# Will this change to a Trainium2 kernel pass its check?

The kernel runs 3 model parts in a row (sdxl, openelm, qwen317) on the 8 cores of one Trainium2 chip. It is written with Tile and Bass and kept as a source tree under src/, which a build step joins into one file. The check builds it, runs it in the instruction-level simulator with the race detector on, and compares the outputs with a reference. The source before the change passes.

## The change

~~~diff
--- a/src/common/fold.py
+++ b/src/common/fold.py
@@ -4,17 +4,17 @@
 EPS_LN, EPS_RMS = 1e-5, 1e-6
 def halves(ap):
     return ap.rearrange("p (a n) -> p a n", a=2)
-def project(s, pair, lhs, w, steps, resid=None):
-    pe, t = s.pe, s.k.t
-    if resid is not None:
-        for b in range(2):
-            pe.eng.matmul(pair[:, b, 0:320], t["identf"][:, :], resid[:, 320 * b:320 * b + 320], start=True, stop=False)
+def start_from(s, pair, resid):
+    for b in range(2):
+        s.pe.eng.matmul(pair[:, b, 0:320], s.k.t["identf"][:, :], resid[:, 320 * b:320 * b + 320], start=True, stop=False)
+def project(s, pair, lhs, w, steps, first=True):
+    pe = s.pe
     for i in steps:
         for b in range(2):
             for c in range(2):
                 col = 640 * c + 320 * b
                 inst = pe.eng.matmul(pair[64 * c:64 * c + 64, b, 0:320], lhs(i), w(i)[:, col:col + 320],
-                                     start=resid is None and i == steps[0], stop=i == steps[-1])
+                                     start=first and i == steps[0], stop=i == steps[-1])
     return pe.did(inst)
 def layer_norm(s, pair, n, gain, bias, xg, xn, st, small, spare):
     k, pe, act, dve = s.k, s.pe, s.act, s.dve
--- a/src/main.py
+++ b/src/main.py
@@ -21,41 +21,42 @@
     for table in (consts.REGIONS, s_plan.REGIONS, e_plan.REGIONS, q_plan.REGIONS):
         t.place_all(table)
     stream = Stream(k, s_loads.loads(k) | e_loads.loads(k) | q_loads.loads(k))
-    stream.go("x", "qkv", "mem", "wo", "wcq")
-    setup.load_first(k)
-    with section(k, "constants") as s:
-        consts.make(s)
-    qkv.run(k)
-    qkv.exchange(k)
-    setup.load(k, tables.small_loads(k))
-    attn.run(k)
-    attn.exchange(k)
-    cross_kv.run(k)
-    cross_kv.exchange(k)
-    stream.go("wco", "gate", "up", hold=["mixR", "ckR", "cvR"])
-    rows.run(k)
-    stream.go("e_wo")
-    ffn.gather(k)
-    stream.go("down", "e_qkv", "e_up", "e_down", hold=["h3Ra", "h3Rb"])
-    ffn.run(k)
-    ffn.exchange(k)
-    hand_over.finish(k)
-    stream.go("q_down", "q_gate0", hold=["rsR"])
-    hand_over.send_out(k)
-    hand_over.run(k)
-    e_qkv.exchange(k)
-    stream.go("q_gate1", "q_up0", hold=["kvR"])
-    hand_over.store_out(k)
-    e_attn.run(k)
-    e_ffn.gather(k)
-    stream.go("q_up1", hold=["e_hR"])
-    e_ffn.run(k)
-    e_ffn.exchange(k)
-    q_intake.run(k)
-    q_ffn.gather(k)
-    q_intake.send_out(k)
-    q_intake.store_out(k)
-    q_ffn.run(k)
-    q_ffn.exchange(k)
-    q_ffn.finish(k)
+    with tc.manual_schedule():
+        stream.go("x", "qkv", "mem", "wo", "wcq")
+        setup.load_first(k)
+        with section(k, "constants") as s:
+            consts.make(s)
+        qkv.run(k)
+        qkv.exchange(k)
+        setup.load(k, tables.small_loads(k))
+        attn.run(k)
+        attn.exchange(k)
+        cross_kv.run(k)
+        cross_kv.exchange(k)
+        stream.go("wco", "gate", "up", hold=["mixR", "ckR", "cvR"])
+        rows.run(k)
+        stream.go("e_wo")
+        ffn.gather(k)
+        stream.go("down", "e_qkv", "e_up", "e_down", hold=["h3Ra", "h3Rb"])
+        ffn.run(k)
+        ffn.exchange(k)
+        hand_over.finish(k)
+        stream.go("q_down", "q_gate0", hold=["rsR"])
+        hand_over.send_out(k)
+        hand_over.run(k)
+        e_qkv.exchange(k)
+        stream.go("q_gate1", "q_up0", hold=["kvR"])
+        hand_over.store_out(k)
+        e_attn.run(k)
+        e_ffn.gather(k)
+        stream.go("q_up1", hold=["e_hR"])
+        e_ffn.run(k)
+        e_ffn.exchange(k)
+        q_intake.run(k)
+        q_ffn.gather(k)
+        q_intake.send_out(k)
+        q_intake.store_out(k)
+        q_ffn.run(k)
+        q_ffn.exchange(k)
+        q_ffn.finish(k)
 
--- a/src/sdxl/cross.py
+++ b/src/sdxl/cross.py
@@ -1,5 +1,5 @@
 from src.common.arena import BF16
-from src.common.fold import halves, project
+from src.common.fold import halves, project, start_from
 from src.common.kernel import Act, Alu, AX
 from src.common.warm import warm
 GROUPS = ((0, 4), (4, 4), (8, 2))
@@ -37,15 +37,49 @@
     pe.wait(act, a)
     dve.wait(pe, pe.did(inst))
     return dve.did(dve.eng.tensor_copy(t["ckT"][:, 8:10, :], view(0)[:, 0:2, :]))
-def attend(s, q):
+def attend(s, q, kept):
     k, t, pe, act, dve = s.k, s.k.t, s.pe, s.act, s.dve
     st = t["stc"]
     nmax, tot, inv = st[:, 0:10], st[:, 10:20], st[:, 20:30]
     banks = [k.pair[0][:, 0, :], k.pair[0][:, 1, :], k.pair[1][:, 0, :]]
     turned_in = [k.pair[2][:, 0, :], k.pair[2][:, 1, :], k.pair[1][:, 1, :]]
     cv = t["cvR"][:].rearrange("p r f -> p (r f)")
-    exps, normed = {}, {}
-    scored = []
+    scored, exps = [], []
+    def softmax(g):
+        b0, n = GROUPS[g]
+        ps, m = scored[g]
+        dve.wait(pe, m)
+        m = dve.did(dve.eng.tensor_reduce(out=nmax[:, b0:b0 + n], in_=ps[:, 0:n, :], axis=AX.X, op=Alu.max, negate=True))
+        act.wait(dve, m)
+        for b in range(b0, b0 + n):
+            m = act.did(act.eng.activation(t["cP"][:, b, :], ps[:, b - b0, :], Act.Exp, bias=nmax[:, b:b + 1], accum_out=tot[:, b:b + 1]))
+        exps.append(m)
+    def turn(g):
+        b0, n = GROUPS[g]
+        dve.wait(act, exps[g])
+        dve.wait(dve, dve.did(dve.eng.reciprocal(inv[:, b0:b0 + n], tot[:, b0:b0 + n])))
+        for b in range(b0, b0 + n):
+            m = dve.did(dve.eng.tensor_scalar(out=t["cP"][:, b, :], in0=t["cP"][:, b, :], scalar1=inv[:, b:b + 1], scalar2=None, op0=Alu.mult))
+        pt = turned_in[g].bitcast(BF16).rearrange("p (b n) -> p b n", b=8)
+        pe.wait(dve, m)
+        for b in range(n):
+            inst = pe.eng.transpose(pt[:, b, :], t["cP"][:, b0 + b, :], t["ident"][:, :])
+        dve.wait(pe, pe.did(inst))
+        return dve.did(dve.eng.tensor_copy(t["cPT"][:, b0:b0 + n, :], pt[:, 0:n, :]))
+    def mix(g, put):
+        b0, n = GROUPS[g]
+        pe.wait(dve, put)
+        mp = k.pair[3][:, g // 2, :].rearrange("p (b n) -> p b n", b=8)
+        lo = b0 - 8 * (g // 2)
+        for b in range(n):
+            for p in range(2):
+                i = b0 + b
+                inst = pe.eng.matmul(mp[64 * p:64 * p + 64, lo + b, :], cv[:, 128 * i + 64 * p:128 * i + 64 * p + 64], t["cPT"][:, i, 64 * p:64 * p + 64], start=True, stop=True)
+        m = pe.did(inst)
+        if g:
+            a, b, src = ((0, 8, mp[:, 0:8, :]), (8, 10, mp[:, 0:2, :]))[g - 1]
+            act.wait(pe, m)
+            pe.wait(act, act.did(act.eng.copy(t["cmT"][:, a:b, :], src)))
     for (b0, n), bank in zip(GROUPS, banks):
         ps = bank.rearrange("p (b n) -> p b n", b=4)
         pe.wait(dve, q if b0 == 8 else q - 1)
@@ -54,38 +88,19 @@
                 rows = slice(64 * p, 64 * p + 64)
                 inst = pe.eng.matmul(ps[rows, b, :], t["cqT"][rows, b0 + b, :], t["ckT"][rows, b0 + b, :], start=True, stop=True)
         scored.append((ps, pe.did(inst)))
-    warm(s, 8, 3, 1)
-    for g, (b0, n) in enumerate(GROUPS):
-        ps, m = scored[g]
-        dve.wait(pe, m)
-        m = dve.did(dve.eng.tensor_reduce(out=nmax[:, b0:b0 + n], in_=ps[:, 0:n, :], axis=AX.X, op=Alu.max, negate=True))
-        act.wait(dve, m)
-        for b in range(b0, b0 + n):
-            exps[g] = act.did(act.eng.activation(t["cP"][:, b, :], ps[:, b - b0, :], Act.Exp, bias=nmax[:, b:b + 1], accum_out=tot[:, b:b + 1]))
-    for g, (b0, n) in enumerate(GROUPS):
-        dve.wait(act, exps[g])
-        dve.wait(dve, dve.did(dve.eng.reciprocal(inv[:, b0:b0 + n], tot[:, b0:b0 + n])))
-        for b in range(b0, b0 + n):
-            normed = dve.did(dve.eng.tensor_scalar(out=t["cP"][:, b, :], in0=t["cP"][:, b, :], scalar1=inv[:, b:b + 1], scalar2=None, op0=Alu.mult))
-        pt = turned_in[g].bitcast(BF16).rearrange("p (b n) -> p b n", b=8)
-        pe.wait(dve, normed)
-        for b in range(n):
-            inst = pe.eng.transpose(pt[:, b, :], t["cP"][:, b0 + b, :], t["ident"][:, :])
-        m = pe.did(inst)
-        lane, out = (act, dve, act)[g], t["cPT"][:, b0:b0 + n, :]
-        lane.wait(pe, m)
-        m = lane.did(lane.eng.tensor_copy(out, pt[:, 0:n, :]) if lane is dve else lane.eng.copy(out, pt[:, 0:n, :]))
-        pe.wait(lane, m)
-        mp = k.pair[3][:, g // 2, :].rearrange("p (b n) -> p b n", b=8)
-        lo = b0 - 8 * (g // 2)
-        for b in range(n):
-            for p in range(2):
-                i = b0 + b
-                inst = pe.eng.matmul(mp[64 * p:64 * p + 64, lo + b, :], cv[:, 128 * i + 64 * p:128 * i + 64 * p + 64], t["cPT"][:, i, 64 * p:64 * p + 64], start=True, stop=True)
-        m = pe.did(inst)
-        if g:
-            lane, a, b, src = ((act, 0, 8, mp[:, 0:8, :]), (dve, 8, 10, mp[:, 0:2, :]))[g - 1]
-            lane.wait(pe, m)
-            m = lane.did(lane.eng.copy(t["cmT"][:, a:b, :], src) if lane is act else lane.eng.tensor_copy(t["cmT"][:, a:b, :], src))
-            pe.wait(lane, m)
+    warm(s, 6, 3, 1)
+    softmax(0)
+    softmax(1)
+    softmax(2)
+    put = turn(0)
+    warm(s, 2, 3, 1)
+    mix(0, put)
+    put = turn(1)
+    pe.wait(act, exps[1])
+    pe.wait(dve, kept)
+    start_from(s, k.pair[0], t["resid"])
+    mix(1, put)
+    put = turn(2)
+    warm(s, 1, 3, 1)
+    mix(2, put)
 
--- a/src/sdxl/rows.py
+++ b/src/sdxl/rows.py
@@ -1,8 +1,7 @@
 from src.common.consts import turn_vectors
-from src.common.fold import halves, layer_norm, project, turn
+from src.common.fold import halves, layer_norm, project, start_from, turn
 from src.common.kernel import Alu
 from src.common.order import section
-from src.common.warm import warm
 from src.sdxl import cross, cross_kv
 def keep(s, pair, i):
     t, dve = s.k.t, s.dve
@@ -15,17 +14,16 @@
     t = k.t
     with section(k, "rows") as s:
         copy = turn_vectors(s, 1, k.pair[3][:, 1, :])
-        warm(s, 12, 3, 0)
         parts = lambda i: 64 if i % 3 == 2 else 128
+        start_from(s, k.pair[0], t["resid"])
         n = project(s, k.pair[0], lambda i: t["mixR"][0:parts(i), i % 3, 64 * (i // 3):64 * (i // 3) + 64],
-                    lambda i: t["s_wo"][0:parts(i), i, :], range(12), resid=t["resid"])
+                    lambda i: t["s_wo"][0:parts(i), i, :], range(12), first=False)
         s.ready(s.pe, n, t["s_wo"])
         n, kept = norm(s, n, 0, t["c_xn"], t["h2T"])
         copied = copy()
         q = cross.queries(s, n, copied)
-        cross.attend(s, q)
-        s.pe.wait(s.dve, kept)
-        n = project(s, k.pair[0], lambda i: t["cmT"][:, i, :], lambda i: t["s_wco"][:, i, :], range(10), resid=t["resid"])
+        cross.attend(s, q, kept)
+        n = project(s, k.pair[0], lambda i: t["cmT"][:, i, :], lambda i: t["s_wco"][:, i, :], range(10), first=False)
         n, kept = norm(s, n, 1, t["f_xn"], t["h3S"])
         s.ready(s.dve, n, t["h3S"])
         s.finished(s.pe, *(t[x] for x in ("mixR", "resid", "identf", "ident", "pair2", "h2T", "s_wco", "ckR", "cq", "cqT", "ckT",
~~~

## Review

The diff moves the residual matmuls into start_from and calls it inside cross.attend on k.pair[0], after softmax reads of that pair. This look opens src/sdxl/cross.py from its head. Which engines read or write k.pair[0] before attend, and what do the return values of queries mean for the waits q and q - 1?

~~~text
$ cat -n src/sdxl/cross.py | sed -n '1,60p'
1	from src.common.arena import BF16
2	from src.common.fold import halves, project
3	from src.common.kernel import Act, Alu, AX
4	from src.common.warm import warm
5	GROUPS = ((0, 4), (4, 4), (8, 2))
6	def queries(s, n, free):
7	    k, t, pe, act, dve = s.k, s.k.t, s.pe, s.act, s.dve
8	    p = k.pair[2]
9	    pe.wait(dve, n)
10	    n = project(s, p, lambda i: t["h2T"][:, i, :], lambda i: t["s_wcq"][:, i, :], range(10))
11	    s.ready(pe, n, t["s_wcq"])
12	    cq = halves(t["cq"][:])
13	    act.wait(pe, n)
14	    a = act.did(act.eng.activation(cq[:, 0, :], p[:, 0, 0:320], Act.Copy, scale=0.125))
15	    dve.wait(pe, n)
16	    d = dve.did(dve.eng.tensor_scalar(out=cq[:, 1, :], in0=p[:, 1, 0:320], scalar1=0.125, scalar2=None, op0=Alu.mult))
17	    ck = t["ckR"][:].rearrange("p r f -> p (r f)")
18	    view = lambda b: k.pair[3][:, b, :].bitcast(BF16).rearrange("p (k n) -> p k n", k=8)
19	    pe.wait(dve, free)
20	    for i in range(8):
21	        inst = pe.eng.transpose(view(1)[:, i, :], ck[:, 128 * i:128 * i + 128], t["ident"][:, :])
22	    m = pe.did(inst)
23	    ps = k.pair[3][:, 0, :].bitcast(BF16)[:, 0:640].rearrange("p (j n) -> p j n", j=5)
24	    pe.wait(act, a)
25	    for j in range(5):
26	        if j == 2:
27	            pe.wait(dve, d)
28	        inst = pe.eng.transpose(ps[:, j, :], t["cq"][:, 128 * j:128 * j + 128], t["ident"][:, :])
29	    n = pe.did(inst)
30	    act.wait(pe, m)
31	    a = act.did(act.eng.copy(t["ckT"][:, 0:8, :], view(1)))
32	    dve.wait(pe, n)
33	    d = dve.did(dve.eng.tensor_copy(t["cqT"][:].rearrange("p (c j) n -> p j c n", c=2), ps.rearrange("p j (c n) -> p j c n", c=2)))
34	    pe.wait(dve, d)
35	    for i in range(2):
36	        inst = pe.eng.transpose(view(0)[:, i, :], ck[:, 1024 + 128 * i:1152 + 128 * i], t["ident"][:, :])
37	    pe.wait(act, a)
38	    dve.wait(pe, pe.did(inst))
39	    return dve.did(dve.eng.tensor_copy(t["ckT"][:, 8:10, :], view(0)[:, 0:2, :]))
40	def attend(s, q):
41	    k, t, pe, act, dve = s.k, s.k.t, s.pe, s.act, s.dve
42	    st = t["stc"]
43	    nmax, tot, inv = st[:, 0:10], st[:, 10:20], st[:, 20:30]
44	    banks = [k.pair[0][:, 0, :], k.pair[0][:, 1, :], k.pair[1][:, 0, :]]
45	    turned_in = [k.pair[2][:, 0, :], k.pair[2][:, 1, :], k.pair[1][:, 1, :]]
46	    cv = t["cvR"][:].rearrange("p r f -> p (r f)")
47	    exps, normed = {}, {}
48	    scored = []
49	    for (b0, n), bank in zip(GROUPS, banks):
50	        ps = bank.rearrange("p (b n) -> p b n", b=4)
51	        pe.wait(dve, q if b0 == 8 else q - 1)
52	        for b in range(n):
53	            for p in range(2):
54	                rows = slice(64 * p, 64 * p + 64)
55	                inst = pe.eng.matmul(ps[rows, b, :], t["cqT"][rows, b0 + b, :], t["ckT"][rows, b0 + b, :], start=True, stop=True)
56	        scored.append((ps, pe.did(inst)))
57	    warm(s, 8, 3, 1)
58	    for g, (b0, n) in enumerate(GROUPS):
59	        ps, m = scored[g]
60	        dve.wait(pe, m)
~~~

Lines 44 and 49-56 put scores of groups 0 and 1 in the two halves of k.pair[0] and group 2 in k.pair[1] half 0; line 39 returns the last DVE count as q. The diff adds warm(s, 2, 3, 1) and warm(s, 1, 3, 1) between turn and mix, and pair[3] is the mix target. Which bank and region does warm, imported at cross.py line 4, write?

~~~text
$ cat -n src/common/warm.py | sed -n '1,30p'
1	def warm(s, n, pair, b):
2	    ident = s.k.t["ident"]
3	    moving = ident[:, :].unsqueeze(1).broadcast_to([128, 4, 128])
4	    for _ in range(n):
5	        s.pe.eng.matmul(s.k.pair[pair][:, b, :], ident[:, :], moving, start=True, stop=True)
~~~

Line 5 of warm.py shows warm fills the whole given bank of k.pair, so the added warms fill pair[3] bank 1, on the PE, ahead of mix(2) which writes that bank. The diff replaces the resid argument of project by a flag first, and puts main's calls from the first stream.go on in manual_schedule. Where else are project, resid, warm, cP, cPT, cmT, stc and manual_schedule used in src?

~~~text
$ grep -rnE 'project\(|resid\b|warm\(|"(cP|cPT|cmT|stc|identf|cqT|ckT)"|manual_schedule|priority|def (wait|did)' src
src/sdxl/intake.py:4:    pool.did(pool.eng.tensor_tensor(out=t["resid"][:], in0=t["xr"][:], in1=t["bias3"][:, 0, :], op=Alu.add))
src/sdxl/intake.py:5:    s.finished(pool, t["xr"], t["bias3"], t["resid"])
src/sdxl/cross.py:10:    n = project(s, p, lambda i: t["h2T"][:, i, :], lambda i: t["s_wcq"][:, i, :], range(10))
src/sdxl/cross.py:31:    a = act.did(act.eng.copy(t["ckT"][:, 0:8, :], view(1)))
src/sdxl/cross.py:33:    d = dve.did(dve.eng.tensor_copy(t["cqT"][:].rearrange("p (c j) n -> p j c n", c=2), ps.rearrange("p j (c n) -> p j c n", c=2)))
src/sdxl/cross.py:39:    return dve.did(dve.eng.tensor_copy(t["ckT"][:, 8:10, :], view(0)[:, 0:2, :]))
src/sdxl/cross.py:42:    st = t["stc"]
src/sdxl/cross.py:55:                inst = pe.eng.matmul(ps[rows, b, :], t["cqT"][rows, b0 + b, :], t["ckT"][rows, b0 + b, :], start=True, stop=True)
src/sdxl/cross.py:57:    warm(s, 8, 3, 1)
src/sdxl/cross.py:64:            exps[g] = act.did(act.eng.activation(t["cP"][:, b, :], ps[:, b - b0, :], Act.Exp, bias=nmax[:, b:b + 1], accum_out=tot[:, b:b + 1]))
src/sdxl/cross.py:69:            normed = dve.did(dve.eng.tensor_scalar(out=t["cP"][:, b, :], in0=t["cP"][:, b, :], scalar1=inv[:, b:b + 1], scalar2=None, op0=Alu.mult))
src/sdxl/cross.py:73:            inst = pe.eng.transpose(pt[:, b, :], t["cP"][:, b0 + b, :], t["ident"][:, :])
src/sdxl/cross.py:75:        lane, out = (act, dve, act)[g], t["cPT"][:, b0:b0 + n, :]
src/sdxl/cross.py:84:                inst = pe.eng.matmul(mp[64 * p:64 * p + 64, lo + b, :], cv[:, 128 * i + 64 * p:128 * i + 64 * p + 64], t["cPT"][:, i, 64 * p:64 * p + 64], start=True, stop=True)
src/sdxl/cross.py:89:            m = lane.did(lane.eng.copy(t["cmT"][:, a:b, :], src) if lane is act else lane.eng.tensor_copy(t["cmT"][:, a:b, :], src))
src/sdxl/attn.py:79:            warm(s, 1, 3, 1)
src/sdxl/rows.py:9:    return dve.did(dve.eng.tensor_tensor(out=halves(t["resid"][:]), in0=pair[:, :, 0:320], in1=halves(t["bias3"][:, i, :]), op=Alu.add))
src/sdxl/rows.py:18:        warm(s, 12, 3, 0)
src/sdxl/rows.py:20:        n = project(s, k.pair[0], lambda i: t["mixR"][0:parts(i), i % 3, 64 * (i // 3):64 * (i // 3) + 64],
src/sdxl/rows.py:21:                    lambda i: t["s_wo"][0:parts(i), i, :], range(12), resid=t["resid"])
src/sdxl/rows.py:28:        n = project(s, k.pair[0], lambda i: t["cmT"][:, i, :], lambda i: t["s_wco"][:, i, :], range(10), resid=t["resid"])
src/sdxl/rows.py:31:        s.finished(s.pe, *(t[x] for x in ("mixR", "resid", "identf", "ident", "pair2", "h2T", "s_wco", "ckR", "cq", "cqT", "ckT",
src/sdxl/rows.py:32:                                          "cvR", "cP", "cPT", "cmT", "c_xn", "f_xn", "stl", "vstage1")), *k.pair)
src/sdxl/rows.py:33:        s.finished(s.act, *(t[x] for x in ("cq", "stl", "epsc", "stc", "cP", "cPT", "cmT")))
src/sdxl/rows.py:34:        s.finished(s.dve, *(t[x] for x in ("resid", "bias3", "norm4", "xg", "vecs1", "h2T", "cq", "cqT", "ckT", "stc", "stl", "cP", "cPT", "cmT", "c_xn", "f_xn")), *k.pair)
src/sdxl/plan.py:15:    ("resid", 133376, [128, 640], F32, "setup", "end"),
src/sdxl/plan.py:44:    ("ckT", 179712, [128, 10, 128], BF16, "s_rows", "s_rows"),
src/sdxl/plan.py:48:    ("cqT", 186112, [128, 10, 64], BF16, "s_rows", "s_rows"),
src/sdxl/plan.py:49:    ("cmT", 187392, [128, 10, 64], BF16, "s_rows", "s_rows"),
src/sdxl/plan.py:50:    ("cP", 194560, [128, 10, 128], BF16, "s_rows", "s_rows"),
src/sdxl/plan.py:51:    ("cPT", 197120, [128, 10, 128], BF16, "s_rows", "s_rows"),
src/sdxl/plan.py:52:    ("stc", 132864, [128, 32], F32, "s_rows", "s_rows"),
src/sdxl/ffn.py:62:        warm(s, 18, 3, 1)
src/sdxl/ffn.py:81:        pe.eng.matmul(p[:, b, 0:320], t["identf"][:, :], t["resid"][:, 320 * b:320 * b + 320], start=True, stop=False)
src/sdxl/qkv.py:25:        warm(s, 4, 3, 0)
src/sdxl/ln1.py:49:    warm(s, 10, 3, 0)
src/qwen317/intake.py:23:        dve.did(dve.eng.tensor_copy(t["resid"][:, 0:512], ps))
src/qwen317/intake.py:24:        s.finished(pe, *(t[x] for x in ("e_rsR", "identf", "ident", "permE", "pair4", "resid", "y1", "q_xn", "ste")), *k.pair[0:3])
src/qwen317/intake.py:26:        s.finished(dve, *(t[x] for x in ("q_xn", "ste", "resid")), *k.pair[0:3])
src/qwen317/ffn.py:63:        warm(s, 10, 3, 1)
(67 lines in all)
~~~

The grep shows resid is written in rows.py line 9 by the DVE in keep, and the diff places pe.wait(dve, kept) ahead of start_from, which reads resid inside attend; 27 of 67 hits were not printed. This look follows those rows.py hits. What is kept, and does each tile have its finished entry under the new engine split?

~~~text
$ cat -n src/sdxl/rows.py | sed -n '1,36p'
1	from src.common.consts import turn_vectors
2	from src.common.fold import halves, layer_norm, project, turn
3	from src.common.kernel import Alu
4	from src.common.order import section
5	from src.common.warm import warm
6	from src.sdxl import cross, cross_kv
7	def keep(s, pair, i):
8	    t, dve = s.k.t, s.dve
9	    return dve.did(dve.eng.tensor_tensor(out=halves(t["resid"][:]), in0=pair[:, :, 0:320], in1=halves(t["bias3"][:, i, :]), op=Alu.add))
10	def norm(s, n, i, xn, out):
11	    k, t = s.k, s.k.t
12	    n = layer_norm(s, k.pair[0], n, t["norm4"][:, 2 * i, :], t["norm4"][:, 2 * i + 1, :], t["xg"], xn, t["stl"], k.pair[1][:, 0, :], (3, 0))
13	    return turn(s, xn, n, out, k.pair[1][:, 1, :]), keep(s, k.pair[0], 1 + i)
14	def run(k):
15	    t = k.t
16	    with section(k, "rows") as s:
17	        copy = turn_vectors(s, 1, k.pair[3][:, 1, :])
18	        warm(s, 12, 3, 0)
19	        parts = lambda i: 64 if i % 3 == 2 else 128
20	        n = project(s, k.pair[0], lambda i: t["mixR"][0:parts(i), i % 3, 64 * (i // 3):64 * (i // 3) + 64],
21	                    lambda i: t["s_wo"][0:parts(i), i, :], range(12), resid=t["resid"])
22	        s.ready(s.pe, n, t["s_wo"])
23	        n, kept = norm(s, n, 0, t["c_xn"], t["h2T"])
24	        copied = copy()
25	        q = cross.queries(s, n, copied)
26	        cross.attend(s, q)
27	        s.pe.wait(s.dve, kept)
28	        n = project(s, k.pair[0], lambda i: t["cmT"][:, i, :], lambda i: t["s_wco"][:, i, :], range(10), resid=t["resid"])
29	        n, kept = norm(s, n, 1, t["f_xn"], t["h3S"])
30	        s.ready(s.dve, n, t["h3S"])
31	        s.finished(s.pe, *(t[x] for x in ("mixR", "resid", "identf", "ident", "pair2", "h2T", "s_wco", "ckR", "cq", "cqT", "ckT",
32	                                          "cvR", "cP", "cPT", "cmT", "c_xn", "f_xn", "stl", "vstage1")), *k.pair)
33	        s.finished(s.act, *(t[x] for x in ("cq", "stl", "epsc", "stc", "cP", "cPT", "cmT")))
34	        s.finished(s.dve, *(t[x] for x in ("resid", "bias3", "norm4", "xg", "vecs1", "h2T", "cq", "cqT", "ckT", "stc", "stl", "cP", "cPT", "cmT", "c_xn", "f_xn")), *k.pair)
~~~

The diff edits project in src/common/fold.py, and cross.py line 2 imports halves and project from it. What do project, layer_norm and turn read and write in PSUM, and which DVE count does layer_norm wait on or return?

~~~text
$ cat -n src/common/fold.py | sed -n '1,60p'
1	from src.common.arena import BF16
2	from src.common.kernel import Act, Alu
3	from src.common.warm import warm
4	EPS_LN, EPS_RMS = 1e-5, 1e-6
5	def halves(ap):
6	    return ap.rearrange("p (a n) -> p a n", a=2)
7	def project(s, pair, lhs, w, steps, resid=None):
8	    pe, t = s.pe, s.k.t
9	    if resid is not None:
10	        for b in range(2):
11	            pe.eng.matmul(pair[:, b, 0:320], t["identf"][:, :], resid[:, 320 * b:320 * b + 320], start=True, stop=False)
12	    for i in steps:
13	        for b in range(2):
14	            for c in range(2):
15	                col = 640 * c + 320 * b
16	                inst = pe.eng.matmul(pair[64 * c:64 * c + 64, b, 0:320], lhs(i), w(i)[:, col:col + 320],
17	                                     start=resid is None and i == steps[0], stop=i == steps[-1])
18	    return pe.did(inst)
19	def layer_norm(s, pair, n, gain, bias, xg, xn, st, small, spare):
20	    k, pe, act, dve = s.k, s.pe, s.act, s.dve
21	    bn, mom, tot = st[:, 0:12].rearrange("p (a b) -> p a b", b=6), st[:, 12:14], st[:, 14:18]
22	    warm(s, 5, *spare)
23	    dve.wait(pe, n)
24	    for b in range(2):
25	        m = dve.did(dve.eng.bn_stats(out=bn[:, b, :], in_=pair[:, b, 0:320]))
26	    dve.wait(dve, m)
27	    dve.wait(dve, dve.did(dve.eng.bn_aggr(out=mom, in_=bn)))
28	    m = dve.did(dve.eng.scalar_tensor_tensor(out=mom[:, 1:2], in0=mom[:, 0:1], scalar=mom[:, 0:1], in1=mom[:, 1:2], op0=Alu.mult, op1=Alu.add))
29	    pe.wait(dve, m)
30	    m = pe.did(pe.eng.matmul(small[:, 0:2], k.t["pair2"][:, :], mom, start=True, stop=True))
31	    warm(s, 6, *spare)
32	    dve.wait(pe, m)
33	    dve.wait(dve, dve.did(dve.eng.tensor_copy(tot[:, 0:2], small[:, 0:2])))
34	    m = dve.did(dve.eng.scalar_tensor_tensor(out=tot[:, 2:3], in0=tot[:, 0:1], scalar=tot[:, 0:1], in1=tot[:, 1:2], op0=Alu.mult, op1=Alu.subtract))
35	    act.wait(dve, m)
36	    r = tot[:, 3:4]
37	    act.wait(act, act.did(act.eng.activation(r, tot[:, 2:3], Act.Ln, scale=-1.0, bias=k.eps[EPS_LN])))
38	    a = act.did(act.eng.activation(r, r, Act.Exp, scale=-0.5))
39	    dve.wait(dve, dve.did(dve.eng.scalar_tensor_tensor(out=halves(xg[:]), in0=pair[:, :, 0:320], scalar=tot[:, 0:1], in1=halves(gain), op0=Alu.subtract, op1=Alu.mult)))
40	    dve.wait(act, a)
41	    return dve.did(dve.eng.scalar_tensor_tensor(out=xn[:], in0=xg[:], scalar=r, in1=bias, op0=Alu.mult, op1=Alu.add))
42	def turn(s, xn, n, out, bank):
43	    k, pe, dve = s.k, s.pe, s.dve
44	    ps = bank.bitcast(BF16)[:, 0:640].rearrange("p (j n) -> p j n", j=5)
45	    pe.wait(dve, n)
46	    for j in range(5):
47	        inst = pe.eng.transpose(ps[:, j, :], xn[:, 128 * j:128 * j + 128], k.t["ident"][:, :])
48	    dve.wait(pe, pe.did(inst))
49	    return dve.did(dve.eng.tensor_copy(out[:].rearrange("p (c j) n -> p j c n", c=2), ps.rearrange("p j (c n) -> p j c n", c=2)))
~~~

rows.py line 13 runs keep after layer_norm and turn, so kept is a DVE count taken before queries; fold.py line 22 warms pair[3] bank 0 through spare. Whether finished entries must match engines was not shown. From the diff's with tc.manual_schedule(), where do the libraries define it, and which refusals or orders hang on it?

~~~text
$ grep -rnE 'manual_schedule|_manual|schedule_mode' lib/concourse
(library or docs, not printed)
~~~

The diff wraps main.py's calls from the first stream.go on, and rows.py lines 16 and 30-34 use section, ready and finished. In src/common, where are section, ready, finished, wait, did and the pairs defined, and is any scheduling context already opened there?

~~~text
$ grep -rnE 'manual_schedule|def |tc\.|tile_critical|wait_op|\.pair\b' src/common
src/common/quarter.py:4:def pick(s, ps, y, lanes, pieces):
src/common/quarter.py:8:def rms_turn(s, ps, n, xn, st, small, bank):
src/common/warm.py:1:def warm(s, n, pair, b):
src/common/warm.py:5:        s.pe.eng.matmul(s.k.pair[pair][:, b, :], ident[:, :], moving, start=True, stop=True)
src/common/outputs.py:3:def clear(s, *buffers):
src/common/outputs.py:7:def to_rank_zero(k, name, dst, src):
src/common/outputs.py:8:    with k.tc.collective(replica_groups=ALL, shared_outs=[dst[:]], sems=1, stream=name) as cc:
src/common/arena.py:6:    def __init__(self, nc, steps):
src/common/arena.py:10:        self.pair = [nc.alloc_psum_tensor(f"pair{i}", [128, 2, 512], F32) for i in range(4)]
src/common/arena.py:11:    def place(self, name, offset, shape, dtype, first, last):
src/common/arena.py:23:    def place_all(self, table):
src/common/arena.py:26:    def __getitem__(self, name):
src/common/banks.py:2:    def __init__(self, s, order=range(8)):
src/common/banks.py:4:    def take(self):
src/common/banks.py:9:        return q, self.s.k.pair[q // 2][:, q % 2, :]
src/common/banks.py:10:    def read(self, q, lane, n):
src/common/peers.py:4:def arms(k):
src/common/peers.py:5:    for arm in k.tc.SwitchCoreId([mybir.EngineType.Pool], n=ARMS):
src/common/peers.py:7:def route(arm, rank, to):
src/common/stream.py:2:def tiles(w, p=128):
src/common/stream.py:4:def runs(w, groups, tiles):
src/common/stream.py:7:    def __init__(self, k, loads):
src/common/stream.py:9:        self.sems = [k.tc.alloc_semaphore(f"stream{i}") for i in range(RING)]
src/common/stream.py:10:    def issue(self, done, steps):
src/common/stream.py:22:    def go(self, *steps, hold=()):
src/common/stream.py:24:        with k.tc.tile_critical(name="stream_" + steps[0], done=done):
src/common/order.py:3:    def __init__(self, name, eng, sem):
src/common/order.py:6:    def start(self):
src/common/order.py:8:    def did(self, inst):
src/common/order.py:12:    def wait(self, lane, n=None):
src/common/order.py:18:    def __init__(self, k, done):
src/common/order.py:23:    def ready(self, lane, n, *tensors):
src/common/order.py:25:    def finished(self, lane, *tensors):
src/common/order.py:27:    def close(self):
src/common/order.py:31:def section(k, name):
src/common/order.py:33:    with k.tc.tile_critical(name=name, done=done):
src/common/setup.py:3:def own_rows(k):
src/common/setup.py:11:def burst(k, name, eng, loads, hold=()):
src/common/setup.py:12:    sem = k.tc.alloc_semaphore(name)
src/common/setup.py:14:    with k.tc.tile_critical(name=name, done={(sem, 16 * len(loads)): [t[:] for t in tensors.values()]}):
(68 lines in all)
~~~

The grep found manual_schedule at tile_rust.pyi line 667, and no opener of it in the printed 40 of 68 src/common hits; section is in order.py line 31 and opens tile_critical. This look follows that to order.py. How do wait, did, ready and finished count, and does a tile missing its last engine's entry matter?

~~~text
$ cat -n src/common/order.py | sed -n '1,45p'
1	from contextlib import contextmanager
2	class Lane:
3	    def __init__(self, name, eng, sem):
4	        self.name, self.eng, self.sem = name, eng, sem
5	        self.start()
6	    def start(self):
7	        self.n, self.seen = 0, {}
8	    def did(self, inst):
9	        inst.then_inc(self.sem, 1)
10	        self.n += 1
11	        return self.n
12	    def wait(self, lane, n=None):
13	        n = lane.n if n is None else n
14	        if self.seen.get(lane.name, 0) < n:
15	            self.eng.wait_ge(lane.sem, n)
16	            self.seen[lane.name] = n
17	class Section:
18	    def __init__(self, k, done):
19	        self.k, self.done, self.last = k, done, []
20	        self.pe, self.act, self.dve, self.pool = (k.lanes[n] for n in ("pe", "act", "dve", "pool"))
21	        for lane in k.lanes.values():
22	            lane.start()
23	    def ready(self, lane, n, *tensors):
24	        self.done.setdefault((lane.sem, n), []).extend(t[:] for t in tensors)
25	    def finished(self, lane, *tensors):
26	        self.last.append((lane, tensors))
27	    def close(self):
28	        for lane, tensors in self.last:
29	            self.ready(lane, lane.n, *tensors)
30	@contextmanager
31	def section(k, name):
32	    done = {}
33	    with k.tc.tile_critical(name=name, done=done):
34	        s = Section(k, done)
35	        yield s
36	        s.close()
~~~

Order.py lines 8-16 count each did on its lane and skip a wait already seen, and line 33 runs a section in one tile_critical; lines 25-29 attach each finished tile to the lane's last count. This look follows tile_rust.pyi line 667. Does manual_schedule keep emission order per engine, and does it refuse tile_critical, collectives or core switches inside?

~~~text
$ cat -n lib/concourse/tile_rust.pyi | sed -n '655,720p'
(library or docs, not printed)
~~~

Lines 667-669 of tile_rust.pyi give the signature of manual_schedule, with an optional engine set. Following the diff's manual_schedule and order.py line 33's tile_critical with done, what do the pages in docs state about program order, sections inside it, and tensors named in done?

~~~text
$ grep -rnE 'manual_schedule|manual schedule|program order|emission order|done=|accumulation group|start=True' docs
(library or docs, not printed)
~~~

Among the hits of the docs grep, 02-tile.md line 184 says that inside the region listed engines, or all engines if none are listed, issue in written order while Tile still adds the data waits. Lines 135-160 and 184 of 02-tile.md bear on the wrap. What does a region refuse, and when can section entry block an engine?

~~~text
$ cat -n docs/trainium-docs/programming-models/02-tile.md | sed -n '132,200p'
(library or docs, not printed)
~~~

02-tile.md lines 182-184 show the region fixes written order on each listed engine, or on every engine without engines=, and itself adds no waits; by line 153, in a section with done each body instruction gets waits for previous work on what it touches, and code after it that relies on how the body used a listed tile waits for the listed value. Following the diff's stream.go lines with hold: which engine issues these loads, and which waits stand ahead on it?

~~~text
$ cat -n src/common/stream.py | sed -n '1,45p'
1	RING = 6
2	def tiles(w, p=128):
3	    return w.rearrange("(k p) n -> p k n", p=p)
4	def runs(w, groups, tiles):
5	    return w.rearrange("(g p j) n -> p g j n", g=groups, j=tiles)
6	class Stream:
7	    def __init__(self, k, loads):
8	        self.k, self.loads, self.i = k, loads, 0
9	        self.sems = [k.tc.alloc_semaphore(f"stream{i}") for i in range(RING)]
10	    def issue(self, done, steps):
11	        sp, counts = self.k.sp, [0] * RING
12	        for step in steps:
13	            for tensor, part, source in self.loads[step]:
14	                r = self.i % RING
15	                if counts[r]:
16	                    sp.wait_ge(self.sems[r], counts[r])
17	                sp.dma_start(out=part, in_=source).then_inc(self.sems[r], 16)
18	                counts[r] += 16
19	                done.setdefault((self.sems[r], counts[r]), []).append(tensor[:])
20	                self.i += 1
21	        return self.sems[r], counts[r]
22	    def go(self, *steps, hold=()):
23	        k, done = self.k, {}
24	        with k.tc.tile_critical(name="stream_" + steps[0], done=done):
25	            for name in hold:
26	                k.sp.keepalive_nop([k.sp.lower_ap(k.t[name][:])])
27	            last = self.issue(done, steps)
28	            done[last].extend(k.t[name][:] for name in hold)
~~~

Stream.py lines 10-28 put the loads on k.sp, behind a keepalive for each held tile, with an explicit wait before a load whose ring semaphore was already used in the same call; the data waits come from Tile. That shows no SP wait on later written work in stream.go, but main.py's collectives and most of its sections were not read, so a block there stays open. What does the check report for the changed kernel?

## Verdict

1. The change fixes issue order, moves the second residual matmuls into attend, copies cPT on DVE and cmT on ACT, and moves or drops warms.
2. Bank overwrite: start_from overwrites scores in pair[0] (cross.py 44). The DVE maximum precedes the ACT exponentials; pe.wait(act, exps[1]) covers both groups because ACT is in order. Closed.
3. resid: keep (rows.py 9) writes it on DVE at count kept; the PE's earlier wait in attend for the later count q covers it before the read. Closed.
4. Accumulation: start_from opens both banks over 128 partitions and 320 columns, as fold.py 9-11 did. Until project continues with start=False, PE writes go to pair[3] and, by transposes, pair[1] half 1. Neither is pair[0]. Closed.
5. Warms: warm.py 5 fills pair[3] half 1. ckT's copy from there (cross.py 31) is awaited at line 37; mix(2) writes it after the last warm. Groups 0 and 1 use half 0. Closed.
6. Lanes: pe.wait(dve, put) covers cPT, and the PE wait on ACT in mix covers cmT before project. Rows.py 31-34 still lists both tiles on PE, ACT and DVE. Closed.
7. Order: 02-tile.md 184 keeps data waits under the region. Stream.py 10-28 names held tiles on SP and waits there for a ring semaphore used again in the same call. Weightiest, and open: collectives and Pool arms in written order were not read; a block or refusal there is less likely than a pass.

Forecast: passes.

## The check

~~~text
tile_stack_sdxl_openelm_qwen317.py: 36 modules, 1474 lines
Relative error of output 0 in the simulator: 4.828e-03
Relative error of output 1 in the simulator: 6.177e-03
Relative error of output 2 in the simulator: 7.318e-03
1 passed
~~~

## What the pass rests on

The check passed with relative errors of at most 7.318e-03, so the block left open did not occur. The pending break puts start_from ahead of turn(1) and drops the ACT wait from the diff's hunk of cross.py. From the settled name RaceCondition, does the library raise it on missing order alone, or only on overlapping times?

~~~text
$ grep -rnE 'RaceCondition|race_detect|race detector' lib/concourse
(library or docs, not printed)
~~~

src/ now holds the changed kernel, and the diff's hunk of src/sdxl/cross.py puts start_from after turn(1) and two PE waits. How do the lines of attend read as they stand now, and which wait already reaches the PE through turn(1) before start_from?

~~~text
$ cat -n src/sdxl/cross.py | sed -n '40,108p'
40	def attend(s, q, kept):
41	    k, t, pe, act, dve = s.k, s.k.t, s.pe, s.act, s.dve
42	    st = t["stc"]
43	    nmax, tot, inv = st[:, 0:10], st[:, 10:20], st[:, 20:30]
44	    banks = [k.pair[0][:, 0, :], k.pair[0][:, 1, :], k.pair[1][:, 0, :]]
45	    turned_in = [k.pair[2][:, 0, :], k.pair[2][:, 1, :], k.pair[1][:, 1, :]]
46	    cv = t["cvR"][:].rearrange("p r f -> p (r f)")
47	    scored, exps = [], []
48	    def softmax(g):
49	        b0, n = GROUPS[g]
50	        ps, m = scored[g]
51	        dve.wait(pe, m)
52	        m = dve.did(dve.eng.tensor_reduce(out=nmax[:, b0:b0 + n], in_=ps[:, 0:n, :], axis=AX.X, op=Alu.max, negate=True))
53	        act.wait(dve, m)
54	        for b in range(b0, b0 + n):
55	            m = act.did(act.eng.activation(t["cP"][:, b, :], ps[:, b - b0, :], Act.Exp, bias=nmax[:, b:b + 1], accum_out=tot[:, b:b + 1]))
56	        exps.append(m)
57	    def turn(g):
58	        b0, n = GROUPS[g]
59	        dve.wait(act, exps[g])
60	        dve.wait(dve, dve.did(dve.eng.reciprocal(inv[:, b0:b0 + n], tot[:, b0:b0 + n])))
61	        for b in range(b0, b0 + n):
62	            m = dve.did(dve.eng.tensor_scalar(out=t["cP"][:, b, :], in0=t["cP"][:, b, :], scalar1=inv[:, b:b + 1], scalar2=None, op0=Alu.mult))
63	        pt = turned_in[g].bitcast(BF16).rearrange("p (b n) -> p b n", b=8)
64	        pe.wait(dve, m)
65	        for b in range(n):
66	            inst = pe.eng.transpose(pt[:, b, :], t["cP"][:, b0 + b, :], t["ident"][:, :])
67	        dve.wait(pe, pe.did(inst))
68	        return dve.did(dve.eng.tensor_copy(t["cPT"][:, b0:b0 + n, :], pt[:, 0:n, :]))
69	    def mix(g, put):
70	        b0, n = GROUPS[g]
71	        pe.wait(dve, put)
72	        mp = k.pair[3][:, g // 2, :].rearrange("p (b n) -> p b n", b=8)
73	        lo = b0 - 8 * (g // 2)
74	        for b in range(n):
75	            for p in range(2):
76	                i = b0 + b
77	                inst = pe.eng.matmul(mp[64 * p:64 * p + 64, lo + b, :], cv[:, 128 * i + 64 * p:128 * i + 64 * p + 64], t["cPT"][:, i, 64 * p:64 * p + 64], start=True, stop=True)
78	        m = pe.did(inst)
79	        if g:
80	            a, b, src = ((0, 8, mp[:, 0:8, :]), (8, 10, mp[:, 0:2, :]))[g - 1]
81	            act.wait(pe, m)
82	            pe.wait(act, act.did(act.eng.copy(t["cmT"][:, a:b, :], src)))
83	    for (b0, n), bank in zip(GROUPS, banks):
84	        ps = bank.rearrange("p (b n) -> p b n", b=4)
85	        pe.wait(dve, q if b0 == 8 else q - 1)
86	        for b in range(n):
87	            for p in range(2):
88	                rows = slice(64 * p, 64 * p + 64)
89	                inst = pe.eng.matmul(ps[rows, b, :], t["cqT"][rows, b0 + b, :], t["ckT"][rows, b0 + b, :], start=True, stop=True)
90	        scored.append((ps, pe.did(inst)))
91	    warm(s, 6, 3, 1)
92	    softmax(0)
93	    softmax(1)
94	    softmax(2)
95	    put = turn(0)
96	    warm(s, 2, 3, 1)
97	    mix(0, put)
98	    put = turn(1)
99	    pe.wait(act, exps[1])
100	    pe.wait(dve, kept)
101	    start_from(s, k.pair[0], t["resid"])
102	    mix(1, put)
103	    put = turn(2)
104	    warm(s, 1, 3, 1)
105	    mix(2, put)
~~~

The grep placed RaceCondition at race_detector.pyi line 41 and PsumBankConflict at line 44. Cross.py lines 59 and 64 give the PE the ACT order of exps[1] through turn(1), besides line 99. Does race_detector.pyi say whether a PE write over an ACT read needs overlapping times to be reported?

~~~text
$ cat -n lib/concourse/race_detector.pyi | sed -n '1,75p'
(library or docs, not printed)
~~~

Race_detector.pyi lines 44-49 answer by order: if two engines use the same bank of PSUM in the same quadrant of 32 partitions and no order holds between their accesses, that is a conflict, for reads too and whether or not the bytes overlap. In cross.py line 95's turn(0) orders only exps[0], while lines 59 and 64 in turn(1) order exps[1], doubling line 99. With start_from ahead of turn(1) and without line 99, is ACT's read of pair[0] half 1 left unordered?

Lines 98 and 99 of cross.py place start_from behind ACT's exponentials of group 1, which read pair[0] half 1. Line 99 alone is redundant, since turn(1) makes DVE wait for exps[1] and the PE wait for DVE, so both guards go: start_from moves ahead of turn(1) and line 99 is dropped. The PE then knows exps[0] through put of turn(0), and DVE's maxima, but not exps[1]. Its residual matmul into half 1 may overwrite scores still being read, a PSUM bank conflict between PE and ACT.

~~~diff
--- a/src/sdxl/cross.py
+++ b/src/sdxl/cross.py
@@ -95,10 +95,9 @@
     put = turn(0)
     warm(s, 2, 3, 1)
     mix(0, put)
-    put = turn(1)
-    pe.wait(act, exps[1])
     pe.wait(dve, kept)
     start_from(s, k.pair[0], t["resid"])
+    put = turn(1)
     mix(1, put)
     put = turn(2)
     warm(s, 1, 3, 1)
~~~

The build succeeds, and the run stops with a data race, likely PsumBankConflict, between the PE's residual matmul in fold.py and ACT's exponential in cross.py line 55, on pair0 half 1.

~~~text
tile_stack_sdxl_openelm_qwen317.py: 36 modules, 1473 lines
E   concourse.bass_interp.WorkerRaceCondition: Worker process crashed during simulation: 1 (exit code 1), 2 (exit code 1), 3 (exit code 1), 4 (exit code 1), 5 (exit code 1), 6 (exit code 1), 7 (exit code 1), 8 (exit code 1)
E   Worker 1 raised bass_rust.PsumBankConflict: PSUM bank conflict (core 0): PE WRITE(pair0) and the earlier Activation READ(pair0) both use PSUM bank 1, partitions 0-31, and nothing orders them: the earlier instruction is Activation instruction #47 and engine PE is only synchronized with Activation instructions through #43. Two engines may not access one 2048-byte PSUM bank within the same 32-partition quadrant at the same time, reads included and whether or not their bytes overlap (here partitions 0-127 on Activation and 0-127 on PE): the bank is one single-ported RAM per partition and the hardware does not arbitrate. On trn2 the NEFF runs to completion and NRT reports TRAINIUM_NC_ERROR_TYPE_PSUM_COLLISION (NRT_EXEC_COMPLETED_WITH_ERR, code 1004), a colliding read can return corrupted data and a colliding Activation or DVE write is mostly dropped; measured for every pairing of a PE write, an Activation read or write and a DVE read or write in one block, clean across quadrants and across banks. Order the two with a semaphore wait, or put them on different banks. (neuron-cc's schedul
E   Prior Instruction I-2056 : ACT Activation out=[dt.bfloat16@timed_kernel/cP_159_set+896:[[1280, 128], [1, 128]], dt.float32@timed_kernel/stc_161_set+17:[[32, 128], [1, 1]]] in=[dt.float32@pair0_set+896:[[1024, 128], [1, 128]], dt.float32@timed_kernel/stc_161_set+7:[[32, 128], [1, 1]], 1, 0] func=ActivationFunctionType.Exp  update:S[lane_act]++1 layer=timed_kernel
E   Current Instruction I-2088 :  PE Matmult out=[dt.float32@pair0_set+512:[[1024, 128], [1, 320]]] in=[dt.float32@timed_kernel/resid_122_set+320:[[640, 128], [1, 320]], dt.float32@timed_kernel/identf_109_set:[[128, 128], [1, 128]]] start_tensor_calc=True stop_tensor_calc=False tile_size=(128, 128) tile_position=(0, 0)  layer=timed_kernel
E   Prior READ AP: PhysicalAccessPattern(ap=[[1024, 128], [1, 128]], offset=896, dtype=dt.float32, dynamic_ap_info=None, memref='pair0', memsetref='pair0_set', shape_register=None, bass_ap=None)
E   Current WRITE AP: PhysicalAccessPattern(ap=[[1024, 128], [1, 320]], offset=512, dtype=dt.float32, dynamic_ap_info=None, memref='pair0', memsetref='pair0_set', shape_register=None, bass_ap=None)
E   Prior Instruction Traceback:
E     File "test_sim_stack_sdxl_openelm_qwen317.py", line 1161, in test_tile_stack_sdxl_openelm_qwen317
E       _rtest()
E     File "test_sim_stack_sdxl_openelm_qwen317.py", line 867, in test_tile_stack_sdxl_openelm_qwen317
E       _ret = tile_stack_sdxl_openelm_qwen317_kernel(tc, ins, outs)
E     File "src/main.py:37, in tile_stack_sdxl_openelm_qwen317_kernel
E       sdxl_rows__run(k)
E     File "src/sdxl/rows.py:25, in sdxl_rows__run
E       sdxl_cross__attend(s, q, kept)
E     File "src/sdxl/cross.py:93, in sdxl_cross__attend
E       softmax(1)
E     File "src/sdxl/cross.py:55, in softmax
E       m = act.did(act.eng.activation(t["cP"][:, b, :], ps[:, b - b0, :], common_kernel__Act.Exp, bias=nmax[:, b:b + 1], accum_out=tot[:, b:b + 1]))
E   Current Instruction Traceback:
E     File "test_sim_stack_sdxl_openelm_qwen317.py", line 1161, in test_tile_stack_sdxl_openelm_qwen317
E       _rtest()
E     File "test_sim_stack_sdxl_openelm_qwen317.py", line 867, in test_tile_stack_sdxl_openelm_qwen317
E       _ret = tile_stack_sdxl_openelm_qwen317_kernel(tc, ins, outs)
E     File "src/main.py:37, in tile_stack_sdxl_openelm_qwen317_kernel
E       sdxl_rows__run(k)
E     File "src/sdxl/rows.py:25, in sdxl_rows__run
E       sdxl_cross__attend(s, q, kept)
E     File "src/sdxl/cross.py:99, in sdxl_cross__attend
E       common_fold__start_from(s, k.pair[0], t["resid"])
E     File "src/common/fold.py:9, in common_fold__start_from
E       s.pe.eng.matmul(pair[:, b, 0:320], s.k.t["identf"][:, :], resid[:, 320 * b:320 * b + 320], start=True, stop=False)
E   (The other workers' errors are in this exception's `raised`, and on stderr.)
1 failed
~~~

## Why

In src/sdxl/cross.py, ACT's exponentials of group 1 (line 55) read scores in half 1 of pair[0], the bank into which start_from then writes from the PE. In the changed kernel, which passed, turn(1) makes DVE wait for exps[1] and the PE wait for DVE, and line 99 has the PE wait for ACT directly. With start_from ahead of turn(1) and line 99 dropped, the run raised PsumBankConflict: the PE was synchronized with ACT through #43, while the read was #47. That patch took both guards at once, so the runs do not show that either alone suffices; nor do they isolate manual_schedule. In both passing versions the second residual matmuls stood behind group 1's transposes, whose waits led from ACT through DVE to the PE; in the failing version they stood ahead, without a direct wait.

Read before the verdict: src/sdxl/cross.py:1-60, src/common/warm.py:1-30, src/sdxl/rows.py:1-36, src/common/fold.py:1-60, src/common/order.py:1-45, lib/concourse/tile_rust.pyi:655-720, docs/trainium-docs/programming-models/02-tile.md:132-200, src/common/stream.py:1-45.
